# Will this change to a Trainium2 kernel pass its check?

The kernel runs 3 model parts in a row (gptneo, yuan, nllbd) on the 8 cores of one Trainium2 chip. It is written with Tile and Bass and kept as a source tree under src/, which a build step joins into one file. The check builds it, runs it in the instruction-level simulator with the race detector on, and compares the outputs with a reference. The source before the change passes.

## The change

~~~diff
--- a/src/common/consts.py
+++ b/src/common/consts.py
@@ -1,8 +1,9 @@
 from src.common.kinds import AX, BF, F32, OP
+from src.yuan.config import RUN, SPAN
 LOW = -2.0 ** 100
 EPS = {"nllbd": 0, "gptneo": 0, "yuan": 1}
 def place(arena):
-    arena.plan("fixed", 0, ("ident_f", [128, 128], F32), ("ident", [128, 128], BF), ("eighth", [128, 128], BF), ("fold", [128, 64], F32),
+    arena.plan("fixed", 0, ("ident_f", [128, 128], F32), ("ident", [128, 128], BF), ("eighth", [128, 128], BF), ("fold", [128, 2 * SPAN], F32), ("blocks", [128, RUN], F32),
                ("mask", [128, 256], BF), ("ones", [1, 128], BF), ("slots_f", [128, 16], F32), ("slots", [128, 16], BF), ("eps", [128, 2], F32), ("pad", [128, 2], F32))
 def make(k):
     nc, pool, dve = k.nc, k.pool, k.dve
@@ -16,7 +17,10 @@
     dve.mark(nc.vector.memset(k.sb("eps")[:, 1:2], 1e-6))
     dve.wait(square)
     dve.mark(nc.vector.tensor_copy(out=k.sb("ident")[:], in_=ident_f[:]))
-    dve.mark(nc.vector.tensor_tensor(out=k.sb("fold")[:], in0=ident_f[:, 0:64], in1=ident_f[:, 64:128], op=OP.add))
+    folds = ident_f[:].rearrange("p (b j) -> p j b", j=2 * SPAN)
+    dve.mark(nc.vector.tensor_reduce(out=k.sb("fold")[:], in_=folds, axis=AX.X, op=OP.add))
+    owned = ident_f[:].rearrange("p (q j) -> p q j", j=SPAN)
+    dve.mark(nc.vector.tensor_reduce(out=k.sb("blocks")[:], in_=owned, axis=AX.X, op=OP.add))
     rows = ident_f[:].rearrange("p (r t) -> p t r", t=16)
     dve.wait(dve.mark(nc.vector.tensor_reduce(out=k.sb("slots_f")[:], in_=rows, axis=AX.X, op=OP.add)))
     dve.mark(nc.vector.tensor_copy(out=k.sb("slots")[:], in_=k.sb("slots_f")[:]))
--- a/src/schedule.py
+++ b/src/schedule.py
@@ -48,20 +48,16 @@
         qk, v, projected = project.run(k, tiles, root)
         qt, new = rope.run(k, qk)
         k.pool.wait(projected)
-        k.pool.mark(nc.gpsimd.memset(k.sb("y_spad")[:], 0.0))
-        cleared = k.pool.mark(nc.gpsimd.memset(k.sb("y_blk")[:], 0.0))
         memory.clear(k)
         kept = []
         for c in range(CHUNKS):
             if c + AHEAD < CHUNKS:
                 turned.append(keys.turn_chunk(k, c + AHEAD, landed[c + AHEAD], free))
-            scored = scores.chunk(k, c, turned[c][0], qt)
-            if c % 4 == 3:
-                kept += scores.keep(k, c // 4, scored, cleared)
+            scored = scores.chunk(k, c, turned[c][0], qt, kept)
         landed = [y_loads.cache(k, "v", c, (turned[c][1],)) for c in range(CHUNKS)]
         n_loads.memory(k, (projected, scored))
-        normed, diag = soften.rows(k, kept, new)
-        weights = soften.columns(k, normed, cleared)
+        normed, diag = soften.rows(k, kept[-1], new)
+        weights = soften.columns(k, normed)
         values.begin(k, v, diag)
         for c in range(4):
             mixed = values.chunk(k, c, landed[c], weights)
--- a/src/yuan/config.py
+++ b/src/yuan/config.py
@@ -1,13 +1,18 @@
 TILES = 16
 CHUNKS = 8
-PAIRS = 8
+RUN = 8
+PACK = RUN // 2
+SPAN = 128 // RUN
+GROUPS = 128 // PACK
+PER_CHUNK = GROUPS // CHUNKS
+BLOCKS = PER_CHUNK * RUN
 AHEAD = 3
 SCALE = 0.088388348
 KEY_BANKS = (0, 1, 2, 3)
 TURN_BANKS = (6, 7)
 QK_BANK, V_BANK, Q_BANK = 4, 5, 6
 SCORE_BANKS = (4, 5)
-FOLD_BANK, BACK_BANK = 6, 7
+FOLD_BANK, BACK_BANKS = 6, (7, 4)
 MIX_BANKS = (0, 1)
 OUT_BANKS = (2, 3)
 
--- a/src/yuan/keys.py
+++ b/src/yuan/keys.py
@@ -1,16 +1,18 @@
 from src.common import evac, turn
-from src.yuan.config import KEY_BANKS, PAIRS
+from src.yuan.config import BLOCKS, KEY_BANKS
 EMPTIES = "DADAD"
+PER_BANK = 8
 def turn_chunk(k, c, landed, free):
     kv, kt = k.sb(f"y_kv{c}"), k.sb("y_kt")
     k.pe.wait(landed)
     points = []
-    for j, bank in enumerate(KEY_BANKS):
+    for j in range(BLOCKS // PER_BANK):
+        bank = KEY_BANKS[j % len(KEY_BANKS)]
         k.pe.wait(free.get(bank))
-        read = turn.blocks(k, bank, [kv[:, 2 * j + i, a * 128:a * 128 + 128] for i in range(2) for a in range(4)])
+        read = turn.blocks(k, bank, [kv[:, j * PER_BANK + i, :] for i in range(PER_BANK)])
         lane = k.dve if EMPTIES[(c * len(KEY_BANKS) + j) % 5] == "D" else k.act
-        n = c * PAIRS + 2 * j
-        free[bank] = evac.copy(k, lane, kt[:, n:n + 2].rearrange("p n a s -> p (n a s)"), k.half(bank), read)
+        at = c * BLOCKS + j * PER_BANK
+        free[bank] = evac.copy(k, lane, kt[:, at:at + PER_BANK, :].rearrange("p b s -> p (b s)"), k.half(bank), read)
         points.append(free[bank])
     k.ends(read, f"y_kv{c}")
     return points, read
--- a/src/yuan/loads.py
+++ b/src/yuan/loads.py
@@ -1,4 +1,4 @@
-from src.yuan.config import CHUNKS, PAIRS, TILES
+from src.yuan.config import CHUNKS, PER_CHUNK, RUN, TILES
 def shards(cols, heads):
     return {"yuan_w_q": cols, "yuan_w_k": cols, "yuan_w_v": cols, "yuan_w_o": cols, "yuan_k_past": heads, "yuan_v_past": heads}
 def weights(k):
@@ -7,6 +7,6 @@
     w = k.ins["yuan_w_o"].rearrange("(k e) n -> e k n", e=128)
     return k.stream.group("heads", k.nc.gpsimd, [("y_wo", lambda t, j=j: t[:, j, :], w[:, j, :]) for j in range(TILES)])
 def cache(k, which, c, after):
-    source = k.ins[f"yuan_{which}_past"].rearrange("(c n b) h (s r) e -> c (b h s) n (r e)", c=CHUNKS, n=PAIRS, r=4)
-    return k.stream.load(f"y_kv{c}", source[c], after=after)
+    source = k.ins[f"yuan_{which}_past"].rearrange("(c n b) h (s r) e -> c (b h s) n (r e)", c=CHUNKS, n=PER_CHUNK, r=RUN)
+    return k.stream.load(f"y_kv{c}", source[c], lambda t: t[:].rearrange("p (n r) e -> p n (r e)", r=RUN), after=after)
 
--- a/src/yuan/plan.py
+++ b/src/yuan/plan.py
@@ -1,14 +1,17 @@
 from src.common.kinds import BF, F32
-from src.yuan.config import CHUNKS, PAIRS
+from src.yuan.config import BLOCKS, CHUNKS, GROUPS, PACK, RUN, SPAN
 KB = 1024
 def place(arena):
-    arena.plan("flow", 0, *((f"y_kv{c}", [128, PAIRS, 512], BF) for c in range(CHUNKS)))
-    arena.plan("keys", 0, ("y_kt", [128, 64, 4, 128], BF))
+    arena.plan("flow", 0, *((f"y_kv{c}", [128, BLOCKS, 128], BF) for c in range(CHUNKS)))
+    arena.plan("keys", 0, ("y_kt", [128, CHUNKS * BLOCKS, 128], BF))
+    arena.plan("keys", 44 * KB, ("y_pn", [128, RUN, PACK, 2, SPAN], BF))
     arena.plan("near", 0, *((f"y_w{n}", [128, 16, 256], BF) for n in "qkvo"))
+    arena.plan("near", 16 * KB, ("y_blk", [128, PACK, 2, RUN, GROUPS], BF))
     arena.plan("work", 0, ("y_h", [128, 16, 128], BF), ("y_qk", [128, 4, 2, 64], F32), ("y_t1", [128, 4, 2, 64], F32), ("y_t2", [128, 4, 2, 64], F32),
-               ("y_rot", [128, 4, 2, 64], BF), ("y_qt", [128, 64, 2, 2], BF), ("y_dg", [128, 2, 128], BF), ("y_pe", [128, 4, 2, 32], F32),
-               ("y_pn", [128, 4, 2, 2, 32], BF), ("y_mt0", [128, 128], BF), ("y_mt1", [128, 128], BF), ("y_vnew", [128, 2, 128], BF))
-    arena.plan("work", 0, ("y_spad", [128, 4, 128], F32), ("y_blk", [128, 4, 4, 64], BF), ("y_ys0", [64, 256], BF), ("y_ys1", [64, 256], BF))
+               ("y_rot", [128, 4, 2, 64], BF), ("y_qt", [128, 128, 2], BF), ("y_dg", [128, 2, 128], BF), ("y_pe", [128, RUN, 2, SPAN], F32),
+               ("y_mt0", [128, 128], BF), ("y_mt1", [128, 128], BF), ("y_vnew", [128, 2, 128], BF), ("y_ys0", [64, 256], BF), ("y_ys1", [64, 256], BF))
+    arena.plan("work", 0, ("y_spad", [128, RUN, GROUPS, PACK], F32))
+    arena.plan("work", 8 * KB, ("y_own", [128, BLOCKS, PACK, 2], F32))
     arena.plan("work", 6 * KB, ("y_sq1", [128, 1024], BF), ("y_sq2", [128, 1024], BF))
     arena.plan("fixed", 7 * KB - 64, ("y_stat", [128, 16], F32))
     arena.plan("mail", 8 * KB, ("mix0", [128, 8, 128], BF), ("mix1", [128, 8, 128], BF), ("y1", [128, 8, 256], BF))
--- a/src/yuan/rope.py
+++ b/src/yuan/rope.py
@@ -13,8 +13,8 @@
     k.pe.wait(turned)
     q = turn.blocks(k, Q_BANK, [rot[:, i].rearrange("p a b -> p (a b)") for i in range(2)])
     dve.wait(q)
-    pq = k.half(Q_BANK)[:, 0:256].rearrange("e (h n b) -> e h n b", h=2, b=2)
-    qt = dve.mark(nc.vector.tensor_copy(out=k.sb("y_qt")[:].rearrange("e n b h -> e h n b"), in_=pq))
+    pq = k.half(Q_BANK)[:, 0:256].rearrange("e (h t) -> e h t", h=2)
+    qt = dve.mark(nc.vector.tensor_copy(out=k.sb("y_qt")[:].rearrange("e t h -> e h t"), in_=pq))
     for i in range(2):
         new = dve.mark(nc.vector.scalar_tensor_tensor(
             out=t1[:, 0:1].rearrange("p a b c -> p (a b c)"), in0=rot[:, i].rearrange("p a b -> p (a b)"), scalar=1.0,
--- a/src/yuan/scores.py
+++ b/src/yuan/scores.py
@@ -1,28 +1,22 @@
-from src.common import evac
-from src.yuan.config import CHUNKS, PAIRS, SCORE_BANKS
-HALF = CHUNKS // 2
-def bank(k, half):
-    return k.bank(SCORE_BANKS[half]).rearrange("p (n a q) -> p n a q", a=4, q=4)
-def chunk(k, c, keys, queries):
-    nc, kt, qt, out = k.nc, k.sb("y_kt"), k.sb("y_qt"), bank(k, c // HALF)
-    k.pe.wait(queries, *keys)
-    for n in range(PAIRS):
-        for a in range(4):
-            first, last = c % HALF == n == a == 0, c % HALF == HALF - 1 and n == PAIRS - 1 and a == 3
-            m = nc.tensor.matmul(out=out[:, c % HALF * PAIRS + n, a, :], lhsT=kt[:, c * PAIRS + n, a, :],
-                                 rhs=qt[:, c * PAIRS + n].rearrange("e b h -> e (b h)"), start=first, stop=last, skip_group_check=True)
+from src.common.kinds import OP
+from src.yuan.config import BLOCKS, PACK, PER_CHUNK, RUN, SCORE_BANKS
+def chunk(k, c, keys, queries, kept):
+    nc, dve, kt, qt = k.nc, k.dve, k.sb("y_kt"), k.sb("y_qt")
+    out = k.bank(SCORE_BANKS[c % 2])[:, 0:BLOCKS * RUN].rearrange("p (n q) -> p n q", q=RUN)
+    k.pe.wait(queries, *keys, *kept[c - 2:c - 1] if c > 1 else ())
+    for j in range(BLOCKS):
+        group = c * PER_CHUNK + j // RUN
+        m = nc.tensor.matmul(out=out[:, j, :], lhsT=kt[:, c * BLOCKS + j, :], rhs=qt[:, group * PACK:group * PACK + PACK, :].rearrange("e b h -> e (b h)"),
+                             start=j == 0, stop=j == BLOCKS - 1, skip_group_check=True)
     p = k.pe.mark(m)
     if c == 0:
         k.ends(p, "y_kt")
+    own = k.sb("y_own")
+    dve.wait(p, *kept[-1:])
+    mine = k.sb("blocks")[:].unsqueeze(1).broadcast_to([128, BLOCKS, RUN])
+    dve.wait(dve.mark(nc.vector.tensor_tensor(out=own[:].rearrange("p n b h -> p n (b h)"), in0=out, in1=mine, op=OP.mult)))
+    spad = k.sb("y_spad")[:, :, c * PER_CHUNK:c * PER_CHUNK + PER_CHUNK, :].rearrange("p a n b -> p n a b")
+    halves = own[:].rearrange("p (n a) b h -> p n a b h", a=RUN)
+    kept.append(dve.mark(nc.vector.tensor_tensor(out=spad, in0=halves[:, :, :, :, 0], in1=halves[:, :, :, :, 1], op=OP.add)))
     return p
-def keep(k, half, scored, cleared):
-    spad, source, n = k.sb("y_spad"), bank(k, half), HALF * PAIRS
-    points = []
-    for q in range(4):
-        lane = k.dve if q < 2 else k.act
-        lane.wait(cleared)
-        rows = slice(32 * q, 32 * q + 32)
-        out = spad[rows].rearrange("p a (n b) -> p b n a", b=2)[:, q // 2, half * n:half * n + n, :]
-        points.append(evac.copy(k, lane, out, source[rows, :, :, q], scored))
-    return points
 
--- a/src/yuan/soften.py
+++ b/src/yuan/soften.py
@@ -1,14 +1,15 @@
-from src.common import evac, turn
+from src.common import turn
 from src.common.kinds import AX, FN, OP
-from src.yuan.config import BACK_BANK, FOLD_BANK, SCALE
+from src.yuan.config import BACK_BANKS, FOLD_BANK, GROUPS, PACK, RUN, SCALE, SPAN
 def rows(k, kept, new):
     nc, pe, act, dve = k.nc, k.pe, k.act, k.dve
-    s = k.bank(FOLD_BANK)[:, 0:256].rearrange("p (a h s) -> p a h s", a=4, h=2)
+    s = k.bank(FOLD_BANK)[:, 0:256].rearrange("p (a h s) -> p a h s", a=RUN, h=2)
     spad, e, pn, dg, stat = k.sb("y_spad"), k.sb("y_pe"), k.sb("y_pn"), k.sb("y_dg"), k.sb("y_stat")
     fresh, top, low, gap, total = (stat[:, a:a + 2] for a in (4, 6, 8, 10, 12))
-    pe.wait(*kept)
-    for a in range(4):
-        m = nc.tensor.matmul(out=s[:, a].rearrange("p h s -> p (h s)"), lhsT=spad[:, a, :], rhs=k.sb("fold")[:], start=a == 0, stop=a == 3, skip_group_check=True)
+    pe.wait(kept)
+    for a in range(RUN):
+        m = nc.tensor.matmul(out=s[:, a].rearrange("p h s -> p (h s)"), lhsT=spad[:, a].rearrange("p n b -> p (n b)"), rhs=k.sb("fold")[:],
+                             start=a == 0, stop=a == RUN - 1, skip_group_check=True)
     dve.wait(pe.mark(m), new)
     dve.wait(dve.mark(nc.vector.tensor_reduce(out=top, in_=s.rearrange("p a h s -> p h a s"), axis=AX.XY, op=OP.max)))
     dve.wait(dve.mark(nc.vector.tensor_tensor(out=top, in0=top, in1=fresh, op=OP.max)))
@@ -22,22 +23,27 @@
     dve.wait(act.mark(nc.scalar.activation(out=gap, in_=gap, func=FN.Exp)))
     dve.wait(dve.mark(nc.vector.tensor_tensor(out=total, in0=total, in1=gap, op=OP.add)))
     dve.wait(dve.mark(nc.vector.reciprocal(out=total, in_=total)))
-    dve.wait(dve.mark(nc.vector.tensor_tensor(out=gap, in0=gap, in1=total, op=OP.mult)))
+    d = dve.mark(nc.vector.tensor_tensor(out=gap, in0=gap, in1=total, op=OP.mult))
     for i in range(2):
-        both = e[:, :, i, :].unsqueeze(2).broadcast_to([128, 4, 2, 32])
-        p = dve.mark(nc.vector.tensor_scalar(out=pn[:, :, :, i, :], in0=both, scalar1=total[:, i:i + 1], scalar2=None, op0=OP.mult))
+        each = e[:, :, i, :].unsqueeze(2).broadcast_to([128, RUN, PACK, SPAN])
+        p = dve.mark(nc.vector.tensor_scalar(out=pn[:, :, :, i, :], in0=each, scalar1=total[:, i:i + 1], scalar2=None, op0=OP.mult))
+    dve.wait(d)
     for i in range(2):
         d = dve.mark(nc.vector.tensor_scalar(out=dg[:, i, :], in0=k.sb("ident")[:], scalar1=gap[:, i:i + 1], scalar2=None, op0=OP.mult))
     return p, d
-def columns(k, ready, cleared):
-    pn, blk = k.sb("y_pn"), k.sb("y_blk")
+def columns(k, ready):
+    nc, dve, pn, blk, half = k.nc, k.dve, k.sb("y_pn"), k.sb("y_blk"), GROUPS // 2
     k.pe.wait(ready)
-    back = turn.blocks(k, BACK_BANK, [pn[:, a].rearrange("p b h s -> p (b h s)") for a in range(4)])
-    source = k.half(BACK_BANK)[:, 0:512].rearrange("p (a n b) -> p b a n", a=4, b=2)
+    blocks = [pn[:, a].rearrange("p b h s -> p (b h s)") for a in range(RUN)]
     points = []
-    for q in range(4):
-        lane, quadrant = k.dve if q < 2 else k.act, slice(32 * q, 32 * q + 32)
-        lane.wait(cleared)
-        points.append(evac.copy(k, lane, blk[quadrant, q], source[quadrant, q // 2], back))
+    back = [turn.blocks(k, BACK_BANKS[a // 8], blocks[a:a + 8]) for a in range(0, RUN, 8)]
+    for g in (slice(0, half), slice(half, GROUPS)):
+        for i in range(2):
+            for j, p in enumerate(back):
+                dve.wait(p)
+                source = k.half(BACK_BANKS[j]).rearrange("p (a n b) -> p b a n", a=8, b=PACK)[:, :, :, g]
+                own = k.sb("blocks")[:].rearrange("p (b h) -> p b h", h=2)[:, :, i].unsqueeze(2).unsqueeze(3).broadcast_to([128, PACK, 8, half])
+                done = dve.mark(nc.vector.tensor_tensor(out=blk[:, :, i, 8 * j:8 * j + 8, g], in0=source, in1=own, op=OP.mult))
+        points.append(done)
     return points
 
--- a/src/yuan/values.py
+++ b/src/yuan/values.py
@@ -1,27 +1,27 @@
 from src.common import evac
-from src.yuan.config import CHUNKS, MIX_BANKS, PAIRS
+from src.yuan.config import BLOCKS, CHUNKS, MIX_BANKS, PACK, PER_CHUNK, RUN
 HALF = CHUNKS // 2
 def bank(k, half):
-    return k.bank(MIX_BANKS[half])[:, 0:128].rearrange("e (n b h) -> e n b h", b=2, h=2)
+    return k.bank(MIX_BANKS[half])[:, 0:128].rearrange("e (t h) -> e t h", h=2)
 def begin(k, v_ready, dg_ready):
     k.pe.wait(v_ready, dg_ready)
     for half in range(2):
         for i in range(2):
-            k.nc.tensor.matmul(out=bank(k, half)[:, :, :, i], lhsT=k.sb("y_vnew")[:, i, :],
-                               rhs=k.sb("y_dg")[:, i, half * 64:half * 64 + 64].rearrange("p (n b) -> p n b", b=2),
+            k.nc.tensor.matmul(out=bank(k, half)[:, :, i], lhsT=k.sb("y_vnew")[:, i, :], rhs=k.sb("y_dg")[:, i, half * 64:half * 64 + 64],
                                start=i == 0, stop=False, skip_group_check=True)
 def chunk(k, c, landed, weights):
     v, blk, out = k.sb(f"y_kv{c}"), k.sb("y_blk"), bank(k, c // HALF)
-    k.pe.wait(landed, *weights)
-    for n in range(PAIRS):
-        for a in range(4):
-            last = c % HALF == HALF - 1 and n == PAIRS - 1 and a == 3
-            m = k.nc.tensor.matmul(out=out[:, c % HALF * PAIRS + n].rearrange("e b h -> e (b h)"), lhsT=v[:, n, a * 128:a * 128 + 128],
-                                   rhs=blk[:, :, a, c * PAIRS + n], start=False, stop=last, skip_group_check=True)
+    k.pe.wait(landed, weights[c // HALF])
+    for j in range(BLOCKS):
+        group = c * PER_CHUNK + j // RUN
+        at = group * PACK % 64
+        m = k.nc.tensor.matmul(out=out[:, at:at + PACK, :].rearrange("e b h -> e (b h)"), lhsT=v[:, j, :],
+                               rhs=blk[:, :, :, j % RUN, group].rearrange("p b h -> p (b h)"), start=False,
+                               stop=c % HALF == HALF - 1 and j == BLOCKS - 1, skip_group_check=True)
     p = k.pe.mark(m)
     k.ends(p, f"y_kv{c}")
     return p
 def finish(k, half, ready):
-    out = k.sb(f"y_mt{half}")[:].rearrange("e (h n b) -> e n b h", h=2, b=2)
+    out = k.sb(f"y_mt{half}")[:].rearrange("e (h t) -> e t h", h=2)
     k.ends(evac.copy(k, k.dve, out, bank(k, half), ready), f"y_mt{half}")
 
~~~

## Review

The diff rewrites the loop in src/schedule.py: the memsets of y_spad and y_blk go, and scores.chunk now takes the list kept. What else runs around this loop, which tiles does it free or load, and which points does each stage receive?

~~~text
$ cat -n src/schedule.py | sed -n '1,80p'
1	from src.common import consts, vectors, warm
2	from src.common.exchange import Exchange
3	from src.common.kernel import Kernel
4	from src.gptneo import down, loads as g_loads, norm as g_norm, plan as g_plan, reduce, up
5	from src.gptneo.config import TURN_BANKS
6	from src.nllbd.config import CQ_BANK, UP_BANKS, WARM_BANK
7	from src.nllbd import cross, finish, loads as n_loads, memory, mlp, plan as n_plan, residual, rows, self_in, self_mix
8	from src.yuan import keys, loads as y_loads, norm as y_norm, out, plan as y_plan, project, rope, scores, soften, values
9	from src.yuan.config import AHEAD, CHUNKS
10	def shards(cols, rows, vec):
11	    heads = (None, cols[1], None, None)
12	    return {**g_loads.shards(cols, rows, vec), **y_loads.shards(cols, heads), **n_loads.shards(cols, rows, vec)}
13	def run(tc, ins, outs, stack):
14	    k = Kernel(tc, ins, outs, stack)
15	    nc = tc.nc
16	    consts.place(k.arena)
17	    vectors.place(k.arena)
18	    g_plan.place(k.arena)
19	    y_plan.place(k.arena)
20	    n_plan.place(k.arena)
21	    x = Exchange(k, stack, ["parts0", "y0", "mix0", "mix1", "y1", "mixa", "mixc", "parts1", "y2"], 10)
22	    with k.stage("gptneo"):
23	        landed = g_loads.inputs(k)
24	        ups, downs = g_loads.weights(k)
25	        y_loads.weights(k)
26	        small = vectors.load_early(k)
27	        ident = consts.make(k)
28	        late = vectors.load_late(k)
29	        k.table("exp")
30	        spread = vectors.spread_early(k, small, ident, TURN_BANKS[1])
31	        h = g_norm.run(k, landed, spread, ident)
32	        k.table("gelu")
33	        hid = up.run(k, h, ups)
34	        k.table("exp")
35	        vectors.spread_late(k, late, TURN_BANKS[0])
36	        down.run(k, hid, downs)
37	    x.swap_rows(k.arena.peek("parts0")[:], k.arena.peek("g_part")[:])
38	    with k.stage("gptneo_sum"):
39	        reduce.run(k)
40	    x.gather_rows(k.arena.peek("y0")[:], k.arena.peek("g_ys")[:])
41	    with k.stage("yuan"):
42	        landed = [y_loads.cache(k, "k", c, ()) for c in range(CHUNKS)]
43	        y_loads.out_weights(k)
44	        free, turned = {}, []
45	        for c in range(AHEAD):
46	            turned.append(keys.turn_chunk(k, c, landed[c], free))
47	        tiles, root = y_norm.run(k)
48	        qk, v, projected = project.run(k, tiles, root)
49	        qt, new = rope.run(k, qk)
50	        k.pool.wait(projected)
51	        k.pool.mark(nc.gpsimd.memset(k.sb("y_spad")[:], 0.0))
52	        cleared = k.pool.mark(nc.gpsimd.memset(k.sb("y_blk")[:], 0.0))
53	        memory.clear(k)
54	        kept = []
55	        for c in range(CHUNKS):
56	            if c + AHEAD < CHUNKS:
57	                turned.append(keys.turn_chunk(k, c + AHEAD, landed[c + AHEAD], free))
58	            scored = scores.chunk(k, c, turned[c][0], qt)
59	            if c % 4 == 3:
60	                kept += scores.keep(k, c // 4, scored, cleared)
61	        landed = [y_loads.cache(k, "v", c, (turned[c][1],)) for c in range(CHUNKS)]
62	        n_loads.memory(k, (projected, scored))
63	        normed, diag = soften.rows(k, kept, new)
64	        weights = soften.columns(k, normed, cleared)
65	        values.begin(k, v, diag)
66	        for c in range(4):
67	            mixed = values.chunk(k, c, landed[c], weights)
68	        values.finish(k, 0, mixed)
69	    x.gather(k.arena.peek("mix0")[:], k.arena.peek("y_mt0")[:])
70	    with k.stage("yuan_late"):
71	        for c in range(4, CHUNKS):
72	            mixed = values.chunk(k, c, landed[c], weights)
73	        values.finish(k, 1, mixed)
74	    x.gather(k.arena.peek("mix1")[:], k.arena.peek("y_mt1")[:])
75	    with k.stage("yuan_out_early"):
76	        out.run(k, 0)
77	    x.gather(k.arena.peek("y1")[0:64], k.arena.peek("y_ys0")[:])
78	    with k.stage("yuan_out"):
79	        memory_turned = memory.turned(k)
80	        out.run(k, 1)
~~~

The schedule still passes scored and projected to n_loads.memory, while the diff puts y_pn at 44 KB of keys and y_blk at 16 KB of near. Which other tiles does the tree plan in the regions near, keys, work and fixed, and at what offsets?

~~~text
$ grep -rnE 'arena\.plan\(|KB, \(|def (plan|ends|starts|peek|take|wait|mark|half|bank)\b' src
src/gptneo/plan.py:3:    arena.plan("flow", 0, ("g_up", [128, 16, 1024], BF), ("g_down", [128, 8, 2048], BF))
src/gptneo/plan.py:4:    arena.plan("work", 0, ("g_x", [128, 2048], BF), ("g_xn", [128, 2048], BF), ("g_h", [128, 16, 128], BF))
src/gptneo/plan.py:5:    arena.plan("work", 12 * 1024, ("g_stat", [128, 28], F32))
src/gptneo/plan.py:6:    arena.plan("work", 4 * 1024, ("g_part", [128, 2048], BF), ("g_hid", [128, 8, 128], BF))
src/gptneo/plan.py:7:    arena.plan("work", 12 * 1024, ("g_ys", [16, 2048], BF))
src/gptneo/plan.py:8:    arena.plan("mail", 0, ("parts0", [128, 2048], BF), ("y0", [128, 2048], BF))
src/nllbd/plan.py:4:    arena.plan("keys", 0, *((f"n_w{n}", [128, 8, 128], BF) for n in ("q", "k", "v", "cq", "ck", "cv")), ("n_wo", [128, 8, 1024], BF),
src/nllbd/plan.py:6:    arena.plan("near", 0, ("n_mem", [128, 3, 1024], BF), ("n_memt", [128, 8, 384], BF), ("n_ck", [128, 2, 384], BF), ("n_cv", [128, 3, 2, 128], BF),
src/nllbd/plan.py:8:    arena.plan("flow", 0, ("n_xn", [128, 1024], BF), ("n_h", [128, 8, 128], BF), ("n_q", [128, 128], BF), ("n_e", [128, 2, 384], F32), ("n_p", [128, 2, 384], BF),
src/nllbd/plan.py:11:    arena.plan("mail", 16 * KB, ("mixa", [128, 8, 128], BF), ("mixc", [128, 8, 128], BF), ("parts1", [128, 8, 128], BF), ("y2", [128, 8, 128], BF))
src/common/arena.py:21:    def plan(self, region, at, *rows):
src/common/arena.py:30:    def peek(self, name):
src/common/lane.py:12:    def mark(self, instruction):
src/common/lane.py:16:    def wait(self, *points):
src/common/consts.py:5:    arena.plan("fixed", 0, ("ident_f", [128, 128], F32), ("ident", [128, 128], BF), ("eighth", [128, 128], BF), ("fold", [128, 64], F32),
src/common/vectors.py:9:    arena.plan("fixed", 2336, ("gains_b", [128, 96], BF), ("gains", [128, 96], F32), ("bias_rows0", [8, 128], BF), ("bias_rows1", [10, 128], BF),
src/common/kernel.py:21:    def ends(self, point, *names):
src/yuan/values.py:4:def bank(k, half):
src/yuan/plan.py:5:    arena.plan("flow", 0, *((f"y_kv{c}", [128, PAIRS, 512], BF) for c in range(CHUNKS)))
src/yuan/plan.py:6:    arena.plan("keys", 0, ("y_kt", [128, 64, 4, 128], BF))
src/yuan/plan.py:7:    arena.plan("near", 0, *((f"y_w{n}", [128, 16, 256], BF) for n in "qkvo"))
src/yuan/plan.py:8:    arena.plan("work", 0, ("y_h", [128, 16, 128], BF), ("y_qk", [128, 4, 2, 64], F32), ("y_t1", [128, 4, 2, 64], F32), ("y_t2", [128, 4, 2, 64], F32),
src/yuan/plan.py:11:    arena.plan("work", 0, ("y_spad", [128, 4, 128], F32), ("y_blk", [128, 4, 4, 64], BF), ("y_ys0", [64, 256], BF), ("y_ys1", [64, 256], BF))
src/yuan/plan.py:12:    arena.plan("work", 6 * KB, ("y_sq1", [128, 1024], BF), ("y_sq2", [128, 1024], BF))
src/yuan/plan.py:13:    arena.plan("fixed", 7 * KB - 64, ("y_stat", [128, 16], F32))
src/yuan/plan.py:14:    arena.plan("mail", 8 * KB, ("mix0", [128, 8, 128], BF), ("mix1", [128, 8, 128], BF), ("y1", [128, 8, 256], BF))
src/yuan/scores.py:4:def bank(k, half):
~~~

The grep listed every arena.plan in src/; near also holds n_mem, n_memt, n_ck and n_cv, and a further line of src/nllbd/plan.py continues that list, so y_blk at 16 KB and y_pn at 44 KB of keys must be compared with them. What are the full lists and hence the offsets of the nllbd tiles?

~~~text
$ cat -n src/nllbd/plan.py | sed -n '1,14p'
1	from src.common.kinds import BF, F32
2	KB = 1024
3	def place(arena):
4	    arena.plan("keys", 0, *((f"n_w{n}", [128, 8, 128], BF) for n in ("q", "k", "v", "cq", "ck", "cv")), ("n_wo", [128, 8, 1024], BF),
5	               ("n_wco", [128, 8, 1024], BF), ("n_up", [128, 8, 512], BF), ("n_down", [128, 4, 1024], BF), ("n_bo", [1, 1024], BF), ("n_bco", [1, 1024], BF))
6	    arena.plan("near", 0, ("n_mem", [128, 3, 1024], BF), ("n_memt", [128, 8, 384], BF), ("n_ck", [128, 2, 384], BF), ("n_cv", [128, 3, 2, 128], BF),
7	               ("n_kp", [128, 2, 128], BF), ("n_vp", [128, 2, 128], BF))
8	    arena.plan("flow", 0, ("n_xn", [128, 1024], BF), ("n_h", [128, 8, 128], BF), ("n_q", [128, 128], BF), ("n_e", [128, 2, 384], F32), ("n_p", [128, 2, 384], BF),
9	               ("n_pt", [128, 6, 128], BF), ("n_mt", [128, 128], BF), ("n_hid", [128, 4, 128], BF), ("n_part", [128, 8, 128], BF), ("n_ys", [128, 128], BF),
10	               ("n_out0", [128, 512], BF), ("n_out1", [128, 512], BF), ("n_y1", [128, 2048], BF), ("n_stat", [128, 32], F32))
11	    arena.plan("mail", 16 * KB, ("mixa", [128, 8, 128], BF), ("mixc", [128, 8, 128], BF), ("parts1", [128, 8, 128], BF), ("y2", [128, 8, 128], BF))
~~~

The list gives n_vp ending at 15360 + 512 + 512 = 16384 in near, where y_blk begins, and n_up at 6 x 2 + 16 + 16 = 44 KB of keys, where y_pn now lies. When does n_loads write n_up and which other tiles of keys, after which points?

~~~text
$ cat -n src/nllbd/loads.py | sed -n '1,60p'
1	from src.nllbd.config import HIDDEN, MEM_TILES, TILES
2	def shards(cols, rows, vec):
3	    out = {"nllbd_w_" + n: cols for n in ("q", "k", "v", "cq", "ck", "cv", "up")}
4	    out.update({"nllbd_b_" + n: vec for n in ("q", "k", "v", "cq", "ck", "cv", "up", "down")})
5	    return {**out, "nllbd_w_down": rows}
6	def _tiled(k, names, after=()):
7	    return [k.stream.load("n_w" + n, k.ins["nllbd_w_" + n].rearrange("(p k) n -> p k n", k=TILES), after=after) for n in names]
8	def _line(k, name, v):
9	    return k.stream.load(name, k.ins["nllbd_b_" + v].rearrange("(a n) -> a n", a=1))
10	def _whole(k, name, v, n):
11	    w = k.ins["nllbd_" + v].rearrange("(k p) n -> p k n", p=128)
12	    return [k.stream.load(name, w[:, t, :], lambda x: x[:, t, :]) for t in range(n)]
13	def memory(k, after):
14	    k.sp.wait(*after)
15	    _whole(k, "n_mem", "mem", MEM_TILES)
16	    _tiled(k, ("ck", "cv"))
17	def self_weights(k, after):
18	    qkv = _tiled(k, ("q", "k", "v"), after)
19	    line = _line(k, "n_bo", "o")
20	    _whole(k, "n_wo", "w_o", TILES)
21	    return qkv, line
22	def cross_weights(k, after):
23	    q, = _tiled(k, ("cq",), after)
24	    line = _line(k, "n_bco", "co")
25	    _whole(k, "n_wco", "w_co", TILES)
26	    return q, line
27	def mlp_weights(k, after):
28	    up = k.stream.load("n_up", k.ins["nllbd_w_up"].rearrange("(p k) n -> p k n", k=TILES), after=after)
29	    return up, _whole(k, "n_down", "w_down", HIDDEN)
~~~

The n_vp end and the n_up offset came from the plan alone, and the planner decides what shares bytes. How does arena.plan in src/common/arena.py, listed by the earlier grep, place rows, and does it track the last users of an overlapped tile?

~~~text
$ cat -n src/common/arena.py | sed -n '1,60p'
1	from concourse import mybir
2	from src.common.kinds import BF, F32
3	KB = 1024
4	REGIONS = {
5	    "flow": 64 * KB,
6	    "keys": 64 * KB,
7	    "near": 32 * KB,
8	    "mail": 24 * KB,
9	    "work": 16 * KB,
10	    "fixed": 7 * KB,
11	}
12	WIDTH = {BF: 2, F32: 4}
13	class Arena:
14	    def __init__(self, nc, stack):
15	        hold = stack.enter_context(nc.sbuf_tensor("arena", [128, sum(REGIONS.values())], mybir.dt.uint8))
16	        self.nc, self.start, self.tensors, self.used = nc, {}, {}, set()
17	        at = nc.lookup_mloc(hold).addr
18	        assert at % 32 == 0
19	        for region, size in REGIONS.items():
20	            self.start[region], at = at, at + size
21	    def plan(self, region, at, *rows):
22	        for name, shape, dtype in rows:
23	            size = WIDTH[dtype]
24	            for n in shape[1:]:
25	                size *= n
26	            size = -(-size // 32) * 32
27	            assert at + size <= REGIONS[region], f"{name} ends at {at + size} of {region}"
28	            self.tensors[name] = self.nc.alloc_sbuf_tensor_at(name, shape, dtype, offset=self.start[region] + at)
29	            at += size
30	    def peek(self, name):
31	        return self.tensors[name]
32	    def __getitem__(self, name):
33	        self.used.add(name)
34	        return self.tensors[name]
~~~

The n_loads lines show n_up written only in mlp_weights, with n_wck and n_wcv (8 to 12 KB of keys) in memory; arena.py places tiles at fixed offsets; it records the names used but orders no accesses. How do mark and wait in src/common/lane.py, listed by the earlier grep, order accesses, including a wait on its own engine?

~~~text
$ cat -n src/common/lane.py | sed -n '1,50p'
1	from typing import NamedTuple
2	class Point(NamedTuple):
3	    sem: object
4	    value: int
5	    section: int
6	class Lane:
7	    def __init__(self, tc, name, engine):
8	        self.engine, self.sem = engine, tc.alloc_semaphore(name)
9	        self.section, self.count, self.seen = 0, 0, {}
10	    def restart(self, section):
11	        self.section, self.count, self.seen = section, 0, {}
12	    def mark(self, instruction):
13	        instruction.then_inc(self.sem, 1)
14	        self.count += 1
15	        return Point(self.sem, self.count, self.section)
16	    def wait(self, *points):
17	        for p in points:
18	            if p is not None and p.section == self.section and self.seen.get(p.sem.num, 0) < p.value:
19	                self.engine.wait_ge(p.sem, p.value)
20	                self.seen[p.sem.num] = p.value
~~~

The lane lines show count waits skipped once seen or from another section, even on the lane's own count. Hazards opened: score bank 5 (V_BANK) now written at chunk 1, not chunk 4; y_blk over y_wv; y_spad over y_h; y_own over y_t2 and y_sq2; y_pn over y_kt and n_up. Who empties bank 5 and last reads y_wv and y_h in project.run?

~~~text
$ cat -n src/yuan/project.py | sed -n '1,50p'
1	from src.common.kinds import FN, OP
2	from src.yuan.config import QK_BANK, TILES, V_BANK
3	def run(k, tiles, root):
4	    nc, pe, act, dve = k.nc, k.pe, k.act, k.dve
5	    h, w = k.sb("y_h"), [k.sb("y_w" + n) for n in "qkv"]
6	    out = [k.bank(QK_BANK)[:, 0:256], k.bank(QK_BANK)[:, 256:512], k.bank(V_BANK)[:, 0:256]]
7	    for t in range(TILES):
8	        pe.wait(tiles[t])
9	        for i in range(3):
10	            m = nc.tensor.matmul(out=out[i], lhsT=h[:, t, :], rhs=w[i][:, t, :], start=t == 0 and i != 1, stop=t == TILES - 1, skip_group_check=True)
11	    done, r = pe.mark(m), k.sb("y_stat")[:, 2:3]
12	    k.ends(done, "y_wq", "y_wk", "y_wv")
13	    act.wait(done, root)
14	    qk = act.mark(nc.scalar.activation(out=k.sb("y_qk")[:].rearrange("p a b c -> p (a b c)"), in_=k.bank(QK_BANK), func=FN.Copy, scale=r))
15	    dve.wait(done, root)
16	    v = dve.mark(nc.vector.tensor_scalar(out=k.sb("y_vnew")[:].rearrange("p a b -> p (a b)"), in0=out[2], scalar1=r, scalar2=None, op0=OP.mult))
17	    return qk, v, done
~~~

Lines 14 to 16 of project.py show ACT empties bank 4 and DVE empties bank 5 before returning v; its PE mark done follows the y_h and y_wv reads. Whether rope's query point comes later on DVE is left to rope.py. Line 12 calls k.ends, as scores.py does for y_kt at c == 0: what does ends in src/common/kernel.py do, and what is a stage's boundary?

~~~text
$ cat -n src/common/kernel.py | sed -n '1,60p'
1	from contextlib import contextmanager
2	from src.common.arena import Arena
3	from src.common.banks import Banks
4	from src.common.lane import Lane
5	from src.common.stream import Stream
6	class Kernel:
7	    def __init__(self, tc, ins, outs, stack):
8	        nc = tc.nc
9	        self.tc, self.nc, self.ins, self.outs = tc, nc, ins, outs
10	        self.arena, self.banks = Arena(nc, stack), Banks(nc)
11	        self.sb, self.bank, self.half = self.arena.__getitem__, self.banks.floats, self.banks.halves
12	        self.pe, self.act = Lane(tc, "pe", nc.tensor), Lane(tc, "act", nc.scalar)
13	        self.dve, self.pool = Lane(tc, "dve", nc.vector), Lane(tc, "pool", nc.gpsimd)
14	        self.sp = Lane(tc, "sp", nc.sync)
15	        self.lanes = [self.pe, self.act, self.dve, self.pool, self.sp]
16	        self.section, self.done = 0, None
17	        self.stream = Stream(self)
18	        self.tables = {"exp": "natural_log_exp_and_others", "gelu": "gelu_apprx_tanh_and_others"}
19	    def lists(self, point, *tensors):
20	        self.done.setdefault((point.sem, point.value), []).extend(t[:] for t in tensors)
21	    def ends(self, point, *names):
22	        self.named.update(names)
23	        self.lists(point, *(self.arena.peek(n) for n in names))
24	    def set_apart(self):
25	        if (self.dve.sem, self.dve.count) in self.done:
26	            self.dve.mark(self.nc.vector.memset(self.sb("pad")[:, 0:1], 0.0))
27	        if (self.act.sem, self.act.count) in self.done:
28	            self.act.mark(self.nc.scalar.copy(out=self.sb("pad")[:, 1:2], in_=self.sb("eps")[:, 0:1]))
29	    def table(self, which):
30	        self.nc.scalar.preload_act_table_set(self.tables[which])
31	    @contextmanager
32	    def stage(self, name):
33	        self.section += 1
34	        self.done, self.named = {}, set()
35	        for lane in self.lanes:
36	            lane.restart(self.section)
37	        self.stream.restart()
38	        self.arena.used.clear()
39	        self.banks.used.clear()
40	        with self.tc.tile_critical(name=name, done=self.done):
41	            yield
42	            self.set_apart()
43	            last = [(lane.sem, lane.count) for lane in self.lanes if lane.count]
44	            used = [self.arena.peek(n) for n in sorted(self.arena.used - self.named)] + [self.banks.banks[i] for i in sorted(self.banks.used)]
45	            for key in last:
46	                self.done.setdefault(key, []).extend(t[:] for t in used)
~~~

kernel.py lines 42 to 46 release a stage's used but unnamed tiles (y_pn, y_blk, y_own) at every marked lane's last count, while line 21 lists y_kt at the c == 0 point. So n_up's order against y_pn depends on its stage and after points. In which stage does src/schedule.py call mlp_weights, self_weights and cross_weights?

~~~text
$ cat -n src/schedule.py | sed -n '69,125p'
69	    x.gather(k.arena.peek("mix0")[:], k.arena.peek("y_mt0")[:])
70	    with k.stage("yuan_late"):
71	        for c in range(4, CHUNKS):
72	            mixed = values.chunk(k, c, landed[c], weights)
73	        values.finish(k, 1, mixed)
74	    x.gather(k.arena.peek("mix1")[:], k.arena.peek("y_mt1")[:])
75	    with k.stage("yuan_out_early"):
76	        out.run(k, 0)
77	    x.gather(k.arena.peek("y1")[0:64], k.arena.peek("y_ys0")[:])
78	    with k.stage("yuan_out"):
79	        memory_turned = memory.turned(k)
80	        out.run(k, 1)
81	        residual.begin(k)
82	        memory.projected(k, memory_turned)
83	    x.gather(k.arena.peek("y1")[64:128], k.arena.peek("y_ys1")[:])
84	    with k.stage("nllbd_self"):
85	        ready = residual.add_first(k)
86	        qkv, line = n_loads.self_weights(k, ready[:1])
87	        tiles = rows.normed(k, residual.banks(k), "a", ready)
88	        self_mix.mask(k)
89	        self_mix.run(k, *self_in.run(k, tiles, qkv))
90	        residual.add_bias(k, "n_bo", line)
91	        warm.run(k, WARM_BANK, 24)
92	    x.gather(k.arena.peek("mixa")[:], k.arena.peek("n_mt")[:])
93	    with k.stage("nllbd_cross"):
94	        come, ready = residual.add_projected(k, "mixa", "n_wo")
95	        q, line = n_loads.cross_weights(k, (come,))
96	        tiles = rows.normed(k, residual.banks(k), "c", ready)
97	        cross.run(k, tiles, q)
98	        residual.add_bias(k, "n_bco", line)
99	        warm.run(k, CQ_BANK, 24)
100	    nc.sync.dma_start(out=outs[0][:, :], in_=k.arena.peek("y0")[:])
101	    x.gather(k.arena.peek("mixc")[:], k.arena.peek("n_mt")[:])
102	    with k.stage("yuan_rows"):
103	        finish.yuan(k)
104	    with k.stage("nllbd_mlp"):
105	        come, ready = residual.add_projected(k, "mixc", "n_wco")
106	        w_up, w_down = n_loads.mlp_weights(k, (come,))
107	        tiles = rows.normed(k, residual.banks(k), "m", ready)
108	        mlp.down(k, mlp.up(k, tiles, w_up), w_down)
109	        warm.run(k, UP_BANKS[0], 16)
110	    nc.sync.dma_start(out=outs[1][:, :], in_=k.arena.peek("n_y1")[:])
111	    x.swap(k.arena.peek("parts1")[:], k.arena.peek("n_part")[:])
112	    with k.stage("nllbd_sum"):
113	        finish.add_up(k)
114	    x.gather(k.arena.peek("y2")[:], k.arena.peek("n_ys")[:])
115	    with k.stage("nllbd_out"):
116	        finish.out(k)
117	    for c, engine in enumerate((nc.sync, nc.scalar)):
118	        engine.dma_start(out=outs[2][:, c * 512:c * 512 + 512], in_=k.arena.peek(f"n_out{c}")[:])
~~~

Lines 104 to 106 put mlp_weights in stage nllbd_mlp, after chains of gathers and stages following yuan, and lines 79 to 82 run memory.turned after values.chunk ends; n_up therefore comes after y_pn's readers. Next is rope.run, a hunk of the diff: which engines use y_t2 and y_qk, and does the query point come after v's DVE mark and those uses?

~~~text
$ cat -n src/yuan/rope.py | sed -n '1,40p'
1	from src.common import turn
2	from src.common.kinds import OP
3	from src.yuan.config import Q_BANK
4	def run(k, ready):
5	    nc, dve = k.nc, k.dve
6	    qk, t1, t2, rot, stat, angle = (k.sb(n) for n in ("y_qk", "y_t1", "y_t2", "y_rot", "y_stat", "turn"))
7	    cos, sin = (angle[:, a:a + 64].unsqueeze(1).unsqueeze(1).broadcast_to([128, 4, 2, 64]) for a in (0, 64))
8	    dve.wait(ready)
9	    dve.mark(nc.vector.tensor_tensor(out=t1[:], in0=qk[:], in1=cos, op=OP.mult))
10	    dve.wait(dve.mark(nc.vector.tensor_tensor(out=t2[:], in0=qk[:], in1=sin, op=OP.mult)))
11	    dve.mark(nc.vector.tensor_tensor(out=rot[:, :, 0, :], in0=t1[:, :, 0, :], in1=t2[:, :, 1, :], op=OP.subtract))
12	    turned = dve.mark(nc.vector.tensor_tensor(out=rot[:, :, 1, :], in0=t1[:, :, 1, :], in1=t2[:, :, 0, :], op=OP.add))
13	    k.pe.wait(turned)
14	    q = turn.blocks(k, Q_BANK, [rot[:, i].rearrange("p a b -> p (a b)") for i in range(2)])
15	    dve.wait(q)
16	    pq = k.half(Q_BANK)[:, 0:256].rearrange("e (h n b) -> e h n b", h=2, b=2)
17	    qt = dve.mark(nc.vector.tensor_copy(out=k.sb("y_qt")[:].rearrange("e n b h -> e h n b"), in_=pq))
18	    for i in range(2):
19	        new = dve.mark(nc.vector.scalar_tensor_tensor(
20	            out=t1[:, 0:1].rearrange("p a b c -> p (a b c)"), in0=rot[:, i].rearrange("p a b -> p (a b)"), scalar=1.0,
21	            in1=rot[:, 2 + i].rearrange("p a b -> p (a b)"), op0=OP.mult, op1=OP.mult, accum_out=stat[:, 4 + i:5 + i]))
22	        dve.wait(new)
23	    return qt, new
~~~

rope.py lines 8 to 17 are DVE work except PE's wait and turn at lines 13 and 14, and qt comes after v's DVE mark, so the query wait covers bank 5 at chunk 1; y_t2's last reads precede turned, hence qt. Next, src/yuan/soften.py, whose hunks hide lines 15 to 21: which shapes and engines use e, and which waits order gap, total, pn and dg?

~~~text
$ cat -n src/yuan/soften.py | sed -n '1,43p'
1	from src.common import evac, turn
2	from src.common.kinds import AX, FN, OP
3	from src.yuan.config import BACK_BANK, FOLD_BANK, SCALE
4	def rows(k, kept, new):
5	    nc, pe, act, dve = k.nc, k.pe, k.act, k.dve
6	    s = k.bank(FOLD_BANK)[:, 0:256].rearrange("p (a h s) -> p a h s", a=4, h=2)
7	    spad, e, pn, dg, stat = k.sb("y_spad"), k.sb("y_pe"), k.sb("y_pn"), k.sb("y_dg"), k.sb("y_stat")
8	    fresh, top, low, gap, total = (stat[:, a:a + 2] for a in (4, 6, 8, 10, 12))
9	    pe.wait(*kept)
10	    for a in range(4):
11	        m = nc.tensor.matmul(out=s[:, a].rearrange("p h s -> p (h s)"), lhsT=spad[:, a, :], rhs=k.sb("fold")[:], start=a == 0, stop=a == 3, skip_group_check=True)
12	    dve.wait(pe.mark(m), new)
13	    dve.wait(dve.mark(nc.vector.tensor_reduce(out=top, in_=s.rearrange("p a h s -> p h a s"), axis=AX.XY, op=OP.max)))
14	    dve.wait(dve.mark(nc.vector.tensor_tensor(out=top, in0=top, in1=fresh, op=OP.max)))
15	    p = dve.mark(nc.vector.tensor_scalar(out=low, in0=top, scalar1=-SCALE, scalar2=None, op0=OP.mult))
16	    dve.wait(p)
17	    g = dve.mark(nc.vector.scalar_tensor_tensor(out=gap, in0=fresh, scalar=SCALE, in1=low, op0=OP.mult, op1=OP.add))
18	    act.wait(p)
19	    for i in range(2):
20	        act.mark(nc.scalar.activation(out=e[:, :, i, :], in_=s[:, :, i, :], func=FN.Exp, bias=low[:, i:i + 1], scale=SCALE, accum_out=total[:, i:i + 1]))
21	    act.wait(g)
22	    dve.wait(act.mark(nc.scalar.activation(out=gap, in_=gap, func=FN.Exp)))
23	    dve.wait(dve.mark(nc.vector.tensor_tensor(out=total, in0=total, in1=gap, op=OP.add)))
24	    dve.wait(dve.mark(nc.vector.reciprocal(out=total, in_=total)))
25	    dve.wait(dve.mark(nc.vector.tensor_tensor(out=gap, in0=gap, in1=total, op=OP.mult)))
26	    for i in range(2):
27	        both = e[:, :, i, :].unsqueeze(2).broadcast_to([128, 4, 2, 32])
28	        p = dve.mark(nc.vector.tensor_scalar(out=pn[:, :, :, i, :], in0=both, scalar1=total[:, i:i + 1], scalar2=None, op0=OP.mult))
29	    for i in range(2):
30	        d = dve.mark(nc.vector.tensor_scalar(out=dg[:, i, :], in0=k.sb("ident")[:], scalar1=gap[:, i:i + 1], scalar2=None, op0=OP.mult))
31	    return p, d
32	def columns(k, ready, cleared):
33	    pn, blk = k.sb("y_pn"), k.sb("y_blk")
34	    k.pe.wait(ready)
35	    back = turn.blocks(k, BACK_BANK, [pn[:, a].rearrange("p b h s -> p (b h s)") for a in range(4)])
36	    source = k.half(BACK_BANK)[:, 0:512].rearrange("p (a n b) -> p b a n", a=4, b=2)
37	    points = []
38	    for q in range(4):
39	        lane, quadrant = k.dve if q < 2 else k.act, slice(32 * q, 32 * q + 32)
40	        lane.wait(cleared)
41	        points.append(evac.copy(k, lane, blk[quadrant, q], source[quadrant, q // 2], back))
42	    return points
~~~

Soften lines 12 to 30 put e behind DVE's waits on ACT, gap is waited through d, and pe.wait(kept) receives one Point. The cache load newly passes a view lambda with y_kv reshaped, and its class is imported in kernel.py line 5. Does Stream.load in src/common/stream.py take that third argument, and who counts each load's semaphore and waits on after?

~~~text
$ cat -n src/common/stream.py | sed -n '1,60p'
1	from src.common.lane import Point
2	RING = 12
3	class Stream:
4	    def __init__(self, k):
5	        self.k = k
6	        self.sems = [k.tc.alloc_semaphore(f"load{i}") for i in range(RING)]
7	        self.groups = {}
8	        self.turn = 0
9	        self.restart()
10	    def restart(self):
11	        self.counts = [0] * RING
12	    def load(self, name, source, part=None, after=(), run=None):
13	        k, slot = self.k, self.turn % RING
14	        self.turn += 1
15	        sem = self.sems[slot]
16	        if self.counts[slot]:
17	            k.sp.wait(Point(sem, self.counts[slot], k.section))
18	        k.sp.wait(*after)
19	        tensor = k.arena.peek(name)
20	        k.nc.sync.dma_start(out=part(tensor) if part else tensor[:], in_=source, max_dma_last_dim=run).then_inc(sem, 16)
21	        self.counts[slot] += 16
22	        point = Point(sem, self.counts[slot], k.section)
23	        k.lists(point, tensor)
24	        return point
25	    def group(self, label, engine, loads):
26	        k, tensors = self.k, {}
27	        sem = self.groups[label] = k.tc.alloc_semaphore(label)
28	        for name, part, source in loads:
29	            t = tensors.setdefault(name, k.arena.peek(name))
30	            engine.dma_start(out=part(t), in_=source).then_inc(sem, 16)
31	        point = Point(sem, 16 * len(loads), k.section)
32	        k.lists(point, *tensors.values())
33	        return point
~~~

stream.py lines 12 to 24 accept the view as part, raise each ring semaphore by 16 per load, and make SP wait on the slot and on after. The change alters neither the order nor the number of loads. memory.clear, y_norm, banks.py and turn.py were not opened. Does the check confirm that the regrouped kernel passes?

## Verdict

1. The change regroups keys into runs of eight, masks scores with blocks, moves y_blk and y_pn, and enlarges y_spad at its old offset; the memsets and quadrant copies go.
2. Bank 5: first written at chunk 1, formerly chunk 4. project.py line 16 empties it on DVE before rope.py line 17 marks qt, which PE waits on. Later reuse of either score bank waits on kept[c - 2]. Closed.
3. y_own lies inside y_t2 (8 to 9 KB of work), whose reads precede turned, qt and p. y_spad covers y_h, read before done on PE; DVE waits on a later PE mark. Closed.
4. y_blk (16 to 20 KB of near) covers y_wv, read before done; n_vp ends at 16384. Closed.
5. y_pn (44 to 46 KB of keys) covers y_kt blocks read before the fold; n_up is loaded only in nllbd_mlp, and of the tiles in keys memory loads only n_wck and n_wcv, at 8 to 12 KB. Closed.
6. values.chunk takes one DVE count per half; yuan_late skips weights[1] by section, but kernel.py lines 43 to 46 release y_blk at the last counts, likely enough for Tile.
7. Values weigh most: partition p is (b h s), so p // 16 is b * 2 + h, matching blocks; p % 32 matches fold; token group * 4 + b matches qt, the transposed weights and the mix columns. The indices agree.
8. Left open: memory.clear on Pool, which keeps its wait on projected, and turn.blocks with eight blocks, as keys.py already used. Both likely hold.

Forecast: passes.

## The check

~~~text
tile_stack_gptneo_yuan_nllbd.py: 47 modules, 1091 lines
Relative error of output 0 in the simulator: 2.825e-03
Relative error of output 1 in the simulator: 4.175e-03
Relative error of output 2 in the simulator: 6.456e-03
1 passed
~~~

## What the pass rests on

The check passed, with relative errors up to 6.456e-03. Score banks 4 and 5 now alternate every chunk, so PE reuses a bank that DVE has to mask. Does removing the wait on kept[c - 2] in src/yuan/scores.py leave the last chunks unordered, once no further turn_chunk makes PE wait for later DVE copies?

The wait on kept[c - 2] guards a score bank: PE may overwrite it only after DVE has multiplied chunk c - 2 out of it. Up to c = 4, turn_chunk(c + 3) makes PE wait for DVE copies of chunk c + 2, queued after that multiply. From c = 5 no turn_chunk runs. At c = 5 PE has waited for copies of chunk 6, queued before chunk 3's multiply, and turned[5] is older. The matmuls of chunk 5 into bank 5 then race with DVE's read of chunk 3.

~~~diff
--- a/src/yuan/scores.py
+++ b/src/yuan/scores.py
@@ -3,7 +3,7 @@
 def chunk(k, c, keys, queries, kept):
     nc, dve, kt, qt = k.nc, k.dve, k.sb("y_kt"), k.sb("y_qt")
     out = k.bank(SCORE_BANKS[c % 2])[:, 0:BLOCKS * RUN].rearrange("p (n q) -> p n q", q=RUN)
-    k.pe.wait(queries, *keys, *kept[c - 2:c - 1] if c > 1 else ())
+    k.pe.wait(queries, *keys)
     for j in range(BLOCKS):
         group = c * PER_CHUNK + j // RUN
         m = nc.tensor.matmul(out=out[:, j, :], lhsT=kt[:, c * BLOCKS + j, :], rhs=qt[:, group * PACK:group * PACK + PACK, :].rearrange("e b h -> e (b h)"),
~~~

The build succeeds and the simulator's race detector reports a RaceCondition in a score bank, likely bank 5, between PE matmuls of chunk 5 and DVE's masking multiply of chunk 3.

~~~text
tile_stack_gptneo_yuan_nllbd.py: 47 modules, 1091 lines
E   concourse.bass_interp.WorkerRaceCondition: Worker process crashed during simulation: 1 (exit code 1), 2 (exit code 1), 3 (exit code 1), 4 (exit code 1), 5 (exit code 1), 6 (exit code 1), 7 (exit code 1), 8 (exit code 1)
E   Worker 1 raised bass_rust.PsumBankConflict: PSUM bank conflict (core 0): PE WRITE(bank5) and the earlier DVE READ(bank5) both use PSUM bank 5, partitions 0-31, and nothing orders them: the earlier instruction is DVE instruction #75 and engine PE is only synchronized with DVE instructions through #74. Two engines may not access one 2048-byte PSUM bank within the same 32-partition quadrant at the same time, reads included and whether or not their bytes overlap (here partitions 0-127 on DVE and 0-127 on PE): the bank is one single-ported RAM per partition and the hardware does not arbitrate. On trn2 the NEFF runs to completion and NRT reports TRAINIUM_NC_ERROR_TYPE_PSUM_COLLISION (NRT_EXEC_COMPLETED_WITH_ERR, code 1004), a colliding read can return corrupted data and a colliding Activation or DVE write is mostly dropped; measured for every pairing of a PE write, an Activation read or write and a DVE read or write in one block, clean across quadrants and across banks. Order the two with a semaphore wait, or put them on different banks. (neuron-cc's scheduler fences such pairs, in a p
E   Prior Instruction I-1233 : DVE TensorTensor wait:S[dve]>=71 out=[dt.float32@timed_kernel/y_own_156_set:[[256, 128], [1, 256]]] in=[dt.float32@bank5_set:[[512, 128], [1, 256]], dt.float32@timed_kernel/blocks_100_set:[[8, 128], [0, 32], [1, 8]]] op=AluOpType.mult  update:S[dve]++1 layer=timed_kernel
E   Current Instruction I-1318 :  PE Matmult out=[dt.float32@bank5_set:[[512, 128], [1, 8]]] in=[dt.bfloat16@timed_kernel/y_qt_147_set+160:[[256, 128], [1, 8]], dt.bfloat16@timed_kernel/y_kt_135_set+20480:[[32768, 128], [1, 128]]] start_tensor_calc=True stop_tensor_calc=False tile_size=(128, 128) tile_position=(0, 0)  layer=timed_kernel
E   Prior READ AP: PhysicalAccessPattern(ap=[[512, 128], [1, 256]], offset=0, dtype=dt.float32, dynamic_ap_info=None, memref='bank5', memsetref='bank5_set', shape_register=None, bass_ap=None)
E   Current WRITE AP: PhysicalAccessPattern(ap=[[512, 128], [1, 8]], offset=0, dtype=dt.float32, dynamic_ap_info=None, memref='bank5', memsetref='bank5_set', shape_register=None, bass_ap=None)
E   Prior Instruction Traceback:
E     File "test_sim_stack_gptneo_yuan_nllbd.py", line 1161, in test_tile_stack_gptneo_yuan_nllbd
E       _rtest()
E     File "test_sim_stack_gptneo_yuan_nllbd.py", line 867, in test_tile_stack_gptneo_yuan_nllbd
E       _ret = tile_stack_gptneo_yuan_nllbd_kernel(tc, ins, outs)
E     File "src/main.py:9, in tile_stack_gptneo_yuan_nllbd_kernel
E       schedule__run(tc, ins, outs, stack)
E     File "src/schedule.py:56, in schedule__run
E       scored = yuan_scores__chunk(k, c, turned[c][0], qt, kept)
E     File "src/yuan/scores.py:17, in yuan_scores__chunk
E       dve.wait(dve.mark(nc.vector.tensor_tensor(out=own[:].rearrange("p n b h -> p n (b h)"), in0=out, in1=mine, op=common_kinds__OP.mult)))
E   Current Instruction Traceback:
E     File "test_sim_stack_gptneo_yuan_nllbd.py", line 1161, in test_tile_stack_gptneo_yuan_nllbd
E       _rtest()
E     File "test_sim_stack_gptneo_yuan_nllbd.py", line 867, in test_tile_stack_gptneo_yuan_nllbd
E       _ret = tile_stack_gptneo_yuan_nllbd_kernel(tc, ins, outs)
E     File "src/main.py:9, in tile_stack_gptneo_yuan_nllbd_kernel
E       schedule__run(tc, ins, outs, stack)
E     File "src/schedule.py:56, in schedule__run
E       scored = yuan_scores__chunk(k, c, turned[c][0], qt, kept)
E     File "src/yuan/scores.py:9, in yuan_scores__chunk
E       m = nc.tensor.matmul(out=out[:, j, :], lhsT=kt[:, c * yuan_config__BLOCKS + j, :], rhs=qt[:, group * yuan_config__PACK:group * yuan_config__PACK + yuan_config__PACK, :].rearrange("e b h -> e (b h)"),
E   (The other workers' errors are in this exception's `raised`, and on stderr.)
1 failed
~~~

## Why

In src/yuan/scores.py the changed kernel alternates score banks 4 and 5 by chunk. From chunk 2 on, it hands pe.wait the point kept[c - 2], which DVE marks after the multiply that reads chunk c - 2 out of the bank. The check passed with that point in the wait. With only that point removed, worker 1 raised PsumBankConflict in bank 5: PE's matmul of chunk 5 (y_kt offset 20480) against DVE instruction #75, the multiply into y_own, while PE was synchronized with DVE only through #74. The runs do not isolate the placements of y_blk, y_pn, y_spad and y_own, or the index mapping.

In these runs PE's matmul into a score bank held where DVE's earlier read of that bank was ordered before it, and met a conflict where it was not.

Read before the verdict: src/schedule.py:1-80, src/nllbd/plan.py:1-14, src/nllbd/loads.py:1-60, src/common/arena.py:1-60, src/common/lane.py:1-50, src/yuan/project.py:1-50, src/common/kernel.py:1-60, src/schedule.py:69-125, src/yuan/rope.py:1-40, src/yuan/soften.py:1-43, src/common/stream.py:1-60.
